# Will this change to a Trainium2 kernel pass its check?

The kernel runs 3 model parts in a row (ast, owsm, falcon3) on the 8 cores of one Trainium2 chip. It is written with Tile and Bass and kept as a source tree under src/, which a build step joins into one file. The check builds it, runs it in the instruction-level simulator with the race detector on, and compares the outputs with a reference. The source before the change passes.

## The change

~~~diff
--- a/src/ast/attend.py
+++ b/src/ast/attend.py
@@ -22,7 +22,9 @@
         out, mixed, root = sent(a)[part(h)[0], :, h // 2, :], mixed.rearrange("p (c t) -> p c t", c=8), root.rearrange("p (c t) -> p c t", c=8)
         done.append(s.dve.step(nc.vector.tensor_tensor(out, mixed, root, ALU.mult)))
         return done[-1]
-    Pipeline(s, tiles, part, finish).run({1: lambda: s.pe.wait(*project.values(s, l, relayed))})
+    values = project.Values(s, l, relayed)
+    values.part(0)
+    Pipeline(s, tiles, lambda t: t % 2 == 1, part, finish).run({1: lambda: values.part(1), 2: lambda: values.part(2), 3: values.ready})
     arrived, free = s.exchange.scatter(f"scatter_a{l}", got(a), sent(a), "R p s b t -> s p b (R t)", [done[-1]])
     s.free.give("send", free)
     return arrived
--- a/src/ast/config.py
+++ b/src/ast/config.py
@@ -1,8 +1,8 @@
 LAYERS, D, KT, FF = 2, 768, 6, 3072
 Q, HALF = 320, 40
 Q_TILES = ((0, 107), (107, 107), (214, 106))
-LOADS = [("a0up4", "a1qkv"), ("a1up5", "in3")]
+LOADS = [("a0down1", "a1up4"), ("in2", "out1")]
 EXCHANGES = ["gather_a0", "scatter_a0", "gather_a1", "scatter_a1", "y0"]
 TURN_BANKS, OUT_BANKS, BACK_BANKS, UP_BANKS, BIAS_BANK, WARM_BANK = (4, 5), (0, 1), (4, 5), (2, 3, 6, 7), 7, 6
-WARM_NORM, WARM_GATHER, WARM_SCATTER, WARM_FEED = 12, (8, 12), 8, 7
+WARM_NORM, WARM_GATHER, WARM_SCATTER, WARM_FEED = 10, (3, 2), 7, 6
 
--- a/src/ast/project.py
+++ b/src/ast/project.py
@@ -55,21 +55,26 @@
         src = a["hall"][:, 4 * i:4 * i + 4].rearrange("p c (k t) -> p k c t", k=KT)
         mark = s.pool.step(nc.gpsimd.tensor_copy(a["hallk"][:].rearrange("p k (c t) -> p k c t", c=C)[:, :, 4 * i:4 * i + 4], src))
     return mark
-def values(s, l, relayed):
-    nc, a, pe, w = s.nc, s.a, s.pe, s.stream.get(f"a{l}qkv")
-    pe.wait(relayed)
-    marks = []
-    for i, (b, n) in enumerate(((6, 2), (7, 2), (6, 1))):
+class Values:
+    def __init__(self, s, l, relayed):
+        self.s, self.l, self.relayed, self.marks = s, l, relayed, []
+    def part(self, i):
+        s, nc, a, pe = self.s, self.s.nc, self.s.a, self.s.pe
+        b, n, w = (6, 7, 6)[i], (2, 2, 1)[i], s.stream.get(f"a{self.l}qkv")
+        pe.wait(self.relayed)
         s.free.take(pe, of=[b])
         for j in range(n):
             t, out = 128 * (2 * i + j), a.bank(b, 384)[:, 192 * j:192 * j + 192]
             nc.tensor.matmul(out, a["ident"][:, 0:1].broadcast_to([128, 128]), a["vrow"][:], start=True, stop=False)
             for k in range(KT):
                 mm = nc.tensor.matmul(out, a["hallk"][:, k, t:t + 128], w[:, k, 384:576], start=False, stop=k == KT - 1)
+        used = pe.step(mm)
         line, copy = ((s.act, nc.scalar.copy), (s.dve, nc.vector.tensor_copy), (s.act, nc.scalar.copy))[i]
-        line.wait(pe.step(mm))
-        marks.append(line.step(copy(a["v"][:, 2 * i:2 * i + n, :].rearrange("p j c -> p (j c)"), a.bank(b, 192 * n))))
-        s.free.give(b, marks[-1])
-    s.stream.done(f"a{l}qkv", pe.last())
-    return marks
+        line.wait(used)
+        self.marks.append(line.step(copy(a["v"][:, 2 * i:2 * i + n, :].rearrange("p j c -> p (j c)"), a.bank(b, 192 * n))))
+        s.free.give(b, self.marks[-1])
+        if i == 2:
+            s.stream.done(f"a{self.l}qkv", used)
+    def ready(self):
+        self.s.pe.wait(*self.marks)
 
--- a/src/common/attention.py
+++ b/src/common/attention.py
@@ -5,7 +5,8 @@
     def __init__(self, q, k, v, nq, group, mix, root, ready, bias=None):
         self.q, self.k, self.v, self.nq, self.group, self.mix, self.root, self.ready, self.bias = q, k, v, nq, group, mix, root, ready, bias
 class Pipeline:
-    def __init__(self, s, tiles, part, finish):
+    def __init__(self, s, tiles, on_dve, part, finish):
+        self.on_dve, self.open = on_dve, []
         self.s, self.nc, self.tiles, self.part, self.finish = s, s.nc, tiles, part, finish
         self.top, self.exp, self.root, self.turned, self.copied, self.mixed = ([None] * len(tiles) for _ in range(6))
     def small(self, t, kind):
@@ -42,7 +43,7 @@
         self.turned[t] = s.pe.step(mm)
         s.dve.wait(self.exp[t])
         self.root[t] = s.dve.step(nc.vector.reciprocal(s.a["roots"][0:n, t:t + 1], self.small(t, 1)))
-        line = s.dve if t % 3 == 2 else s.act
+        line = s.dve if self.on_dve(t) else s.act
         line.wait(self.turned[t], *([self.mixed[t - 2]] if t >= 2 else []))
         copy = nc.scalar.copy if line is s.act else nc.vector.tensor_copy
         self.copied[t] = line.step(copy(s.a["probt"][:, t % 2, :, 0:n], out))
@@ -62,10 +63,8 @@
             mm = nc.tensor.matmul(s.a.bank(b, 512)[:, at:at + x.nq], x.v(j), s.a["probt"][:, t % 2, j, 0:x.nq], start=j == 0, stop=j == 4)
         self.mixed[t] = s.pe.step(mm)
         if t + 1 == len(self.tiles) or self.tiles[t + 1].group != x.group:
-            done = self.close(x, self.mixed[t], rooted if len(banks) == 2 else self.mixed[t])
-            for b in banks:
-                s.free.give(b, done)
-    def close(self, x, mixed, rooted):
+            self.open.append((x, self.mixed[t], rooted if len(banks) == 2 else self.mixed[t], banks))
+    def close(self, x, mixed, rooted, banks):
         s, g = self.s, x.group
         rows, n = self.part(g)
         b, at = x.root
@@ -74,17 +73,20 @@
         s.free.take(s.act, of=[("rootb", g % 2)])
         s.dve.wait(s.act.step(self.nc.scalar.copy(root, s.a.bank(b, 512)[rows, at + x.nq - n:at + x.nq])), mixed)
         done = self.finish(g, s.a.bank(x.mix[0], n)[rows], root)
-        s.free.give(("rootb", g % 2), done)
-        return done
+        for name in (("rootb", g % 2), *banks):
+            s.free.give(name, done)
     def run(self, hooks):
         n = len(self.tiles)
         for t in range(n + 3):
             if t < n:
                 self.scores(t)
+            while self.open:
+                self.close(*self.open.pop())
             if t in hooks:
                 hooks[t]()
             if 0 <= t - 2 < n:
                 self.turn(t - 2)
             if 0 <= t - 3 < n:
                 self.mix(t - 3)
+        self.close(*self.open.pop())
 
--- a/src/common/stream.py
+++ b/src/common/stream.py
@@ -2,15 +2,15 @@
 from src.common.order import Loads
 LANES = 3
 class Piece:
-    def __init__(self, name, shape, parts):
-        self.name, self.shape, self.parts = name, shape, parts
+    def __init__(self, name, shape, parts, late=False):
+        self.name, self.shape, self.parts, self.late = name, shape, parts, late
         self.bytes = arena.size(shape, arena.BF)
 class Stream:
     def __init__(self, tc, sp, pe, touch, pieces):
         self.nc, self.sp, self.pe, self.touch, self.pieces = tc.nc, sp, pe, touch, pieces
         self.lanes = [Loads(tc, f"lane{i}") for i in range(LANES)]
         self.index = {p.name: i for i, p in enumerate(pieces)}
-        self.next, self.limit, self.gates, self.used, self.tile, self.landed = 0, 0, {}, [], {}, {}
+        self.next, self.limit, self.gates, self.marks, self.used, self.tile, self.landed = 0, 0, {}, {}, [], {}, {}
         at, live = arena.RING, []
         for i, p in enumerate(pieces):
             if at + p.bytes > arena.END:
@@ -36,6 +36,11 @@
             line.wait(self.landed[name])
         return self.touch(self.tile[name])
     def done(self, name, mark):
-        self.used += [mark] * (self.index[name] + 1 - len(self.used))
+        last = self.index[name]
+        for i in range(len(self.used), last + 1):
+            if i == last or not self.pieces[i].late:
+                self.marks.setdefault(i, mark)
+        while len(self.used) in self.marks:
+            self.used.append(max([self.marks[len(self.used)], *self.used[-1:]], key=lambda m: m[1]))
         self.run()
 
--- a/src/owsm/attend.py
+++ b/src/owsm/attend.py
@@ -18,7 +18,8 @@
     def finish(g, mixed, root):
         t = 1 + 128 * (g % 5)
         return s.dve.step(nc.vector.tensor_tensor(a["mixn"][part(g)[0], t:t + 128], mixed, root, ALU.mult))
-    Pipeline(s, tiles, part, finish).run({1: lambda: s.pe.wait(*project.values(s, relayed))} | hooks)
+    values = project.Values(s, relayed)
+    Pipeline(s, tiles, lambda t: t % 3 != 0, part, finish).run({0: lambda: values.part(0), 1: lambda: values.part(1), 3: values.ready} | hooks)
     m = a["mixn"][:]
     windows = bass.AP(tensor=m.tensor, offset=m.offset, ap=[list(m.ap[0]), [T, 8], [1, WIN]])
     recv = a["recv"][:].rearrange("p (r t) -> p r t", r=8)[:, :, 0:WIN]
--- a/src/owsm/config.py
+++ b/src/owsm/config.py
@@ -1,11 +1,11 @@
 D, KT, XT = 1024, 8, 6
 TAPS, MERGE_TAPS = 5, 3
 WIN, EDGE = 82, 3
-LOADS = ("oqkv", "merge1", "up1")
+LOADS = ("mdown2", "fdown3")
 EXCHANGES = ["gather_o", "edges", "scatter_o"]
 TURN_BANKS, UNIT_BANKS, GATE_BANKS, UNIT_TURN_BANKS, BIAS_BANK = (4, 5), (2, 3), (0, 1), (6, 7), 7
 CONV_BANKS, LOC_BANKS, ATT_BANKS, MERGE_BANKS = (0, 1), (2, 3), (4, 5), ((6, 7), (0, 1))
 FLIP_BANKS = (2, 3)
 SUM_BANKS, BACK_BANKS, UP_BANKS, WARM_BANK = (2, 3), (4, 5), (0, 1, 6, 7), 4
-WARM_NORM, WARM_MLP = 12, 7
+WARM_NORM, WARM_MLP = 9, 6
 
--- a/src/owsm/layer.py
+++ b/src/owsm/layer.py
@@ -1,9 +1,8 @@
 from src.owsm import attend, edges, local, merge, mlp, norm, output, project, unit
 from src.owsm.config import LOADS
 def attention(s, after, clean, y0):
-    s.stream.allow(LOADS[0], *after)
     got, hloc = norm.run(s, after)
-    s.stream.allow(LOADS[1], got)
+    s.stream.allow(LOADS[0], got)
     x_ready = norm.residual(s, after)
     folded, biases = project.prepare(s)
     cleared = project.clear(s)
@@ -17,7 +16,7 @@
     s.dve.wait(clean, s.toeplitz)
     extended = []
     arrived = attend.run(s, ready, relayed, {6: lambda: extended.append(edges.extend(s, edges_got))})
-    s.stream.allow(LOADS[2], arrived)
+    s.stream.allow(LOADS[1], arrived)
     y0.arrive()
     return arrived, extended[0], x_ready
 def branches(s, arrived, extended, x_ready, taps):
--- a/src/owsm/plan.py
+++ b/src/owsm/plan.py
@@ -9,7 +9,7 @@
     return [Piece(f"{name}{i}", [128, 4, 1024], [(ALL, src[:, i])]) for i in order]
 def pieces(ins):
     qkv = [((ALL, i), ins["owsm_w_" + n][:, :].rearrange("(k p) n -> p k n", p=128)) for i, n in enumerate("qkv")]
-    return (by_columns(ins, "in", "in", (2, 3, 0, 1)) + [Piece("oqkv", [128, 3, 8, 128], qkv)] + by_columns(ins, "out", "out", range(2))
+    return ([Piece("oqkv", [128, 3, 8, 128], qkv, late=True)] + by_columns(ins, "in", "in", (2, 3, 0, 1)) + by_columns(ins, "out", "out", range(2))
             + by_columns(ins, "oo", "o", range(2)) + by_rows(ins, "merge", "merge", (2, 3, 0, 1)) + by_columns(ins, "mup", "mup", range(4))
             + by_rows(ins, "mdown", "mdown", range(4)))
 def rows(ins):
--- a/src/owsm/project.py
+++ b/src/owsm/project.py
@@ -51,20 +51,25 @@
         src = a["hall"][:, 4 * i:4 * i + 4].rearrange("p c (k t) -> p k c t", k=XT)
         mark = s.pool.step(nc.gpsimd.tensor_copy(a["hallk"][:].rearrange("p k (c t) -> p k c t", c=C)[:, :, 4 * i:4 * i + 4], src))
     return mark
-def values(s, relayed):
-    nc, a, pe, w = s.nc, s.a, s.pe, s.stream.get("oqkv")
-    pe.wait(relayed)
-    marks = []
-    for b, j0, n in ((6, 0, 4), (7, 4, 1)):
+class Values:
+    def __init__(self, s, relayed):
+        self.s, self.relayed, self.marks = s, relayed, []
+    def part(self, i):
+        s, nc, a, pe = self.s, self.s.nc, self.s.a, self.s.pe
+        (b, j0, n), w = ((6, 0, 4), (7, 4, 1))[i], s.stream.get("oqkv")
+        pe.wait(self.relayed)
         s.free.take(pe, of=[b])
         for j in range(n):
             t, out = 128 * (j0 + j), a.bank(b, 512)[:, 128 * j:128 * j + 128]
             nc.tensor.matmul(out, a["ident"][:, 0:1].broadcast_to([128, 128]), a["vrow"][:, 0:128], start=True, stop=False)
             for k in range(XT):
                 mm = nc.tensor.matmul(out, a["hallk"][:, k, t:t + 128], w[:, V, k, :], start=False, stop=k == XT - 1)
-        s.act.wait(pe.step(mm))
-        marks.append(s.act.step(nc.scalar.copy(a["v"][:, j0:j0 + n, 0:128], a.bank(b, 128 * n).rearrange("p (j f) -> p j f", j=n))))
-        s.free.give(b, marks[-1])
-    s.stream.done("oqkv", pe.last())
-    return marks
+        used = pe.step(mm)
+        s.act.wait(used)
+        self.marks.append(s.act.step(nc.scalar.copy(a["v"][:, j0:j0 + n, 0:128], a.bank(b, 128 * n).rearrange("p (j f) -> p j f", j=n))))
+        s.free.give(b, self.marks[-1])
+        if i == 1:
+            s.stream.done("oqkv", used)
+    def ready(self):
+        self.s.pe.wait(*self.marks)
 
--- a/src/schedule.py
+++ b/src/schedule.py
@@ -72,7 +72,6 @@
             mark = owsm_layer.branches(s, *marks, made)
         with section(s, "hidden", [y1.done()]):
             got = falcon_norm.send(s, mark)
-            s.stream.allow("fdown3", got)
             y1.send([got])
             res = down.residual(s, y1.rows, y1.got)
             hid = hidden.run(s, falcon_norm.gain(s, got))
~~~

## Review

The diff reorders streamed pieces, adds late marks and defers Pipeline.close. The question here: how does stream.py place pieces in the ring, gate each load, and consume the used list?

~~~text
$ cat -n src/common/stream.py | sed -n '1,60p'
1	from src.common import arena
2	from src.common.order import Loads
3	LANES = 3
4	class Piece:
5	    def __init__(self, name, shape, parts):
6	        self.name, self.shape, self.parts = name, shape, parts
7	        self.bytes = arena.size(shape, arena.BF)
8	class Stream:
9	    def __init__(self, tc, sp, pe, touch, pieces):
10	        self.nc, self.sp, self.pe, self.touch, self.pieces = tc.nc, sp, pe, touch, pieces
11	        self.lanes = [Loads(tc, f"lane{i}") for i in range(LANES)]
12	        self.index = {p.name: i for i, p in enumerate(pieces)}
13	        self.next, self.limit, self.gates, self.used, self.tile, self.landed = 0, 0, {}, [], {}, {}
14	        at, live = arena.RING, []
15	        for i, p in enumerate(pieces):
16	            if at + p.bytes > arena.END:
17	                at = arena.RING
18	            p.at, at = at, at + p.bytes
19	            p.need = max((j + 1 for j, q in live if q.at < p.at + p.bytes and p.at < q.at + q.bytes), default=0)
20	            live = [(j, q) for j, q in live if j >= p.need] + [(i, p)]
21	    def allow(self, last, *marks):
22	        self.gates[self.limit] = marks
23	        self.limit = self.index[last] + 1
24	        self.run()
25	    def run(self):
26	        while self.next < self.limit and self.pieces[self.next].need <= len(self.used):
27	            p, lane = self.pieces[self.next], self.lanes[self.next % LANES]
28	            self.sp.wait(lane.all(), *self.gates.pop(self.next, ()), *self.used[p.need - 1:p.need] if p.need else ())
29	            t = self.tile[p.name] = self.touch(self.nc.alloc_sbuf_tensor_at("w_" + p.name, p.shape, arena.BF, offset=p.at))
30	            for where, src in p.parts:
31	                lane.start(self.nc.sync.dma_start(out=t[where], in_=src))
32	            self.landed[p.name] = lane.all()
33	            self.next += 1
34	    def get(self, name, *lines):
35	        for line in lines or (self.pe,):
36	            line.wait(self.landed[name])
37	        return self.touch(self.tile[name])
38	    def done(self, name, mark):
39	        self.used += [mark] * (self.index[name] + 1 - len(self.used))
40	        self.run()
~~~

Stream places pieces one after another from arena.RING, wraps at arena.END, and starts piece i only when used reaches its need and i is below limit. Question: which pieces does the owsm plan list, with which shapes and parts?

~~~text
$ cat -n src/owsm/plan.py | sed -n '1,50p'
1	from src.common.stream import Piece
2	from src.owsm.config import MERGE_TAPS, TAPS
3	ALL = slice(None)
4	def by_columns(ins, name, key, order):
5	    src = ins["owsm_w_" + key][:, :].rearrange("(k p) n -> p k n", p=128)
6	    return [Piece(f"{name}{i}", [128, 8, 512], [(ALL, src[:, :, 512 * i:512 * i + 512])]) for i in order]
7	def by_rows(ins, name, key, order):
8	    src = ins["owsm_w_" + key][:, :].rearrange("(i k p) n -> p i k n", p=128, k=4)
9	    return [Piece(f"{name}{i}", [128, 4, 1024], [(ALL, src[:, i])]) for i in order]
10	def pieces(ins):
11	    qkv = [((ALL, i), ins["owsm_w_" + n][:, :].rearrange("(k p) n -> p k n", p=128)) for i, n in enumerate("qkv")]
12	    return (by_columns(ins, "in", "in", (2, 3, 0, 1)) + [Piece("oqkv", [128, 3, 8, 128], qkv)] + by_columns(ins, "out", "out", range(2))
13	            + by_columns(ins, "oo", "o", range(2)) + by_rows(ins, "merge", "merge", (2, 3, 0, 1)) + by_columns(ins, "mup", "mup", range(4))
14	            + by_rows(ins, "mdown", "mdown", range(4)))
15	def rows(ins):
16	    out, r = [], 10
17	    for n in ("in", "mup", "o", "out", "merge", "mdown"):
18	        src = ins["owsm_b_" + n][:].rearrange("(r f) -> r f", f=1024)
19	        out.append((r, ["b_" + n], src.shape[0], src, 0))
20	        r += src.shape[0]
21	    return out
22	def projection_rows(ins):
23	    return [(2, ["b_" + n], 1, ins["owsm_b_" + n][:].rearrange("(r f) -> r f", r=1), 128 * i) for i, n in enumerate("qkv")]
24	def columns(ins):
25	    return [([n], ins["owsm_" + n][:].rearrange("(k f) -> k f", f=128)) for n in ("g_a", "b_a", "g_g", "b_g", "g_s", "b_s", "g_m", "b_m")]
26	BIAS16 = ("b_a", 8)
27	def taps(ins):
28	    return [([f"tap{j}" for j in range(TAPS)], ins["owsm_taps"][:, :].rearrange("j (k f) -> (j k) f", f=128))]
29	def merge_taps(ins):
30	    return [([f"mtap{j}" for j in range(MERGE_TAPS)], ins["owsm_merge_taps"][:, :].rearrange("j (k f) -> (j k) f", f=128))]
~~~

The owsm order now starts with oqkv, in2, in3, in0, in1, out0, out1. Question: where do arena.RING and arena.END lie, and which tensors lie near the ring?

~~~text
$ cat -n src/common/arena.py | sed -n '1,70p'
1	from concourse import mybir
2	BF, F32 = mybir.dt.bfloat16, mybir.dt.float32
3	BASE, END = 16512, 229344
4	P, T, C = 128, 80, 8
5	def size(shape, dtype):
6	    n = 1
7	    for d in shape[1:]:
8	        n *= d
9	    return -(-n * (2 if dtype == BF else 4) // 32) * 32
10	def plan(entries, at):
11	    out = {}
12	    for name, shape, dtype in entries:
13	        out[name] = (at, shape, dtype)
14	        at += size(shape, dtype)
15	    return out, at
16	FIXED, AT = plan([
17	    ("ident", [P, P], BF), ("flip", [P, P], BF), ("cols", [P, 384], F32), ("cols16", [P, 32], BF), ("rows", [P, 1024], BF), ("qrows", [P, 640], BF),
18	    ("stats", [P, 64], F32), ("small", [P, 64], F32), ("roots", [P, 16], BF), ("rootb", [P, 2, 320], BF), ("biases", [P, 16], F32), ("x", [P, 1024], F32), ("y_bf", [P, 1024], BF),
19	    ("xhat", [P, 1024], BF), ("xmine", [P, 8 * T], BF), ("hmine", [P, 8, T], BF), ("yt", [P, 8, T], BF), ("hall", [P, C, 6 * T], BF), ("send", [P, 672], BF),
20	    ("recv", [P, C * 84], BF), ("vrow", [P, 192], BF), ("hidt", [P, 24, T], BF), ("spare", [P, 640], BF),
21	], BASE)
22	ATTEND, ATTEND_END = plan([
23	    ("hallk", [P, 6, C * T], BF), ("qt", [P, 2, 640], BF), ("kt", [P, 2, 640], BF), ("v", [P, 5, 192], BF), ("prob", [P, 3, 640], BF), ("probt", [P, 2, 5, P], BF),
24	], AT)
25	OWSM, OWSM_END = plan([
26	    ("hloc", [P, 8, T], BF), ("aext", [P, 8, 82], BF), ("uext", [P, 8, 86], BF), ("edge", [P, 2, 40], BF), ("edges", [P, 10, 2, 40], BF),
27	    ("valid", [P, 96], BF), ("pick", [P, 2, 96], BF), ("gated", [P, 8, 82], BF), ("pair", [P, 16, 82], BF), ("merged", [P, 16, T], BF),
28	    ("taps", [P, 40, P], BF), ("mtaps", [P, 48, P], BF),
29	], ATTEND_END)
30	OVER = [
31	    plan([("raw", [P, 2, P], F32)], FIXED["hidt"][0]), plan([("u32", [P, 1024], F32)], FIXED["hidt"][0]), plan([("biased", [P, 2, 640], F32)], FIXED["hidt"][0]),
32	    plan([("mixn", [P, 672], BF)], FIXED["send"][0]), plan([("toeplitz", [P, 2, 1152], BF)], OWSM["pair"][0]), plan([("hankel", [P, 2, 1152], BF)], OWSM["mtaps"][0] + 7680),
33	    plan([("stage", [P, 3, P], BF)], OWSM["gated"][0]),
34	    plan([("fall", [P, C, 8 * T], BF), ("fh", [P, 16, 96], BF), ("fsilu", [P, 2, 384], F32), ("fhid", [P, 8, 96], BF)], ATTEND["hallk"][0]),
35	    plan([("fpart", [P, 2048], BF), ("fgot", [P, C, 256], BF), ("fres", [P, 256], BF), ("ffin", [P, 256], BF), ("fout", [P, C, 256], BF)], OWSM["taps"][0]),
36	]
37	RING = OWSM_END
38	PLAN = FIXED | ATTEND | OWSM
39	for over, _ in OVER:
40	    PLAN = PLAN | over
41	assert FIXED["hidt"][0] + size([P, 1280], F32) <= AT and OVER[-2][1] <= ATTEND_END and OVER[-1][1] <= OWSM_END
42	class Arena:
43	    def __init__(self, tc):
44	        self.nc = tc.nc
45	        self.slab = self.nc.alloc_sbuf_tensor("arena", [P, (END - self.nc.sbuf_base) // 2 - 64], BF)
46	        self.psum = self.nc.alloc_psum_tensor("banks", [P, 8, 512], F32)
47	        self.t = {name: self.nc.alloc_sbuf_tensor_at(name, shape, dtype, offset=at) for name, (at, shape, dtype) in PLAN.items()}
48	        self.touched = {}
49	    def __getitem__(self, name):
50	        return self.touch(self.t[name])
51	    def touch(self, tensor):
52	        return self.touched.setdefault(tensor.name, tensor)
53	    def bank(self, b, width, n=1):
54	        return self.psum[:, b:b + n, 0:width] if n > 1 else self.psum[:, b, 0:width]
55	    def bank_bf(self, b, width):
56	        return self.psum[:, b, 0:width // 2].bitcast(BF)
~~~

The ring runs from OWSM_END to 229344. Question: in which order does the schedule run layers, sections, exchanges and allow calls?

~~~text
$ cat -n src/schedule.py | sed -n '1,80p'
1	from src.ast import config as ast_config
2	from src.ast import layer as ast_layer
3	from src.ast import plan as ast_plan
4	from src.common import setup
5	from src.common.arena import BF, T
6	from src.common.exchange import CORES, Exchange
7	from src.common.section import section
8	from src.common.state import State
9	from src.common.stream import Stream
10	from src.falcon3 import config as falcon_config
11	from src.falcon3 import down, hidden
12	from src.falcon3 import norm as falcon_norm
13	from src.falcon3 import plan as falcon_plan
14	from src.owsm import config as owsm_config
15	from src.owsm import edges
16	from src.owsm import layer as owsm_layer
17	from src.owsm import plan as owsm_plan
18	from src.owsm import positions
19	from src.owsm import taps
20	class Result:
21	    def __init__(self, s, name, width):
22	        self.s, self.name, self.width = s, name, width
23	        self.rows, self.home = s.nc.dram_tensor(name, [640, width], BF), s.tc.alloc_semaphore(name + "_home")
24	    def send(self, after):
25	        self.got, gone = self.s.exchange.gather(self.name, self.rows[:, :], self.s.a["y_bf"][0:T, 0:self.width], "R t d -> S (R t) d", after)
26	        self.s.free.give("y_bf", gone)
27	    def arrive(self):
28	        self.s.pool.wait(self.got)
29	        self.s.nc.gpsimd.drain().then_inc(self.home, 1)
30	    def done(self):
31	        return self.home, 1, [self.rows[:, :]]
32	    def store(self, out):
33	        for i in range(2):
34	            c = slice(self.width // 2 * i, self.width // 2 * (i + 1))
35	            self.s.nc.sync.dma_start(out=out[:, c], in_=self.rows[:, c])
36	def ast(s):
37	    marks, x = setup.begin(s), s.a["y_bf"][0:T, 0:768]
38	    clean, made, hankel = [], [], []
39	    def columns():
40	        for i, c in enumerate(s.cols[1:]):
41	            c.turn(s.ident, ast_config.TURN_BANKS[i])
42	        clean.append(edges.clear(s))
43	    def diagonals(l):
44	        if l == 0:
45	            hankel.append(positions.load(s))
46	        made.append(taps.build(s, l, ast_config.LAYERS))
47	    def bias():
48	        s.toeplitz = positions.flip(s, hankel[0])
49	    def nothing():
50	        pass
51	    for l in range(ast_config.LAYERS):
52	        others = [bias if l else lambda: setup.rest(s), nothing if l else columns, lambda: diagonals(l)]
53	        marks = ast_layer.run(s, l, x, marks, others)
54	        x = s.a["x"][0:T, 0:768]
55	    return marks, made[-1], clean[0]
56	def run(tc, ins, outs):
57	    s = State(tc, ins, outs)
58	    nc, a = s.nc, s.a
59	    y0, y1 = Result(s, "y0", 768), Result(s, "y1", 1024)
60	    names = ast_config.EXCHANGES + owsm_config.EXCHANGES + falcon_config.EXCHANGES
61	    shared = [a[n][:] for n in ("hall", "recv", "edges", "fall", "fgot", "fout")] + [y0.rows[:, :], y1.rows[:, :]]
62	    with nc.allow_low_precision("bf16 matmul operands"), tc.collective(replica_groups=CORES, shared_outs=shared, sems=2 * len(names)) as handle:
63	        s.exchange = Exchange(s, handle, names)
64	        pieces = ast_plan.pieces(ins) + owsm_plan.pieces(ins) + falcon_plan.pieces(ins)
65	        s.stream = Stream(tc, s.sp, s.pe, a.touch, pieces)
66	        with section(s, "ast"):
67	            mark, made, clean = ast(s)
68	        with section(s, "owsm", [y0.done()]):
69	            marks = owsm_layer.attention(s, mark, clean, y0)
70	        y0.store(outs[0])
71	        with section(s, "branches"):
72	            mark = owsm_layer.branches(s, *marks, made)
73	        with section(s, "hidden", [y1.done()]):
74	            got = falcon_norm.send(s, mark)
75	            s.stream.allow("fdown3", got)
76	            y1.send([got])
77	            res = down.residual(s, y1.rows, y1.got)
78	            hid = hidden.run(s, falcon_norm.gain(s, got))
79	            y1.arrive()
80	        y1.store(outs[1])
~~~

The changed Pipeline defers close and gives banks later. Question: in what order did scores, turn, mix and close take and give banks before the change?

~~~text
$ cat -n src/common/attention.py | sed -n '1,80p'
1	from concourse import mybir
2	ALU, ACT, AX = mybir.AluOpType, mybir.ActivationFunctionType, mybir.AxisListType
3	SCORES, TURN, MIX = ((0, 1), (2, 3)), (4, 5), (6, 7)
4	class Tile:
5	    def __init__(self, q, k, v, nq, group, mix, root, ready, bias=None):
6	        self.q, self.k, self.v, self.nq, self.group, self.mix, self.root, self.ready, self.bias = q, k, v, nq, group, mix, root, ready, bias
7	class Pipeline:
8	    def __init__(self, s, tiles, part, finish):
9	        self.s, self.nc, self.tiles, self.part, self.finish = s, s.nc, tiles, part, finish
10	        self.top, self.exp, self.root, self.turned, self.copied, self.mixed = ([None] * len(tiles) for _ in range(6))
11	    def small(self, t, kind):
12	        n = self.tiles[t].nq
13	        return self.s.a["small"][0:n, 3 * t + kind:3 * t + kind + 1]
14	    def prob(self, t):
15	        return self.s.a["prob"][0:self.tiles[t].nq, t % 3]
16	    def scores(self, t):
17	        s, nc, x = self.s, self.nc, self.tiles[t]
18	        s.pe.wait(*x.ready)
19	        s.free.take(s.pe, of=SCORES[t % 2])
20	        out = s.a.bank(SCORES[t % 2][0], 320, 2)[0:x.nq]
21	        for i in range(2):
22	            mm = nc.tensor.matmul(out[:, i, :], x.q, x.k[:, 320 * i:320 * i + 320], start=True, stop=True)
23	        s.dve.wait(s.pe.step(mm), *([self.exp[t - 2]] if x.bias is not None and t >= 2 else []))
24	        if x.bias is None:
25	            src, sign = out, 1.0
26	            self.top[t] = s.dve.step(nc.vector.tensor_reduce(self.small(t, 0), out, AX.XY, ALU.max, negate=True))
27	        else:
28	            src, sign = s.a["biased"][0:x.nq, t % 2, :].rearrange("q (i r) -> q i r", i=2), -1.0
29	            bias = x.bias.rearrange("q (i r) -> q i r", i=2)
30	            self.top[t] = s.dve.step(nc.vector.tensor_tensor_reduce(src, out, bias, -1.0, 3.0e38, ALU.add, ALU.min, self.small(t, 0)))
31	        s.act.wait(self.top[t], *([self.turned[t - 3]] if t >= 3 else []))
32	        self.exp[t] = s.act.step(nc.scalar.activation(self.prob(t).rearrange("q (i r) -> q i r", i=2), src, ACT.Exp, bias=self.small(t, 0), scale=sign, accum_out=self.small(t, 1)))
33	        for b in SCORES[t % 2]:
34	            s.free.give(b, self.exp[t] if x.bias is None else self.top[t])
35	    def turn(self, t):
36	        s, nc, n, b = self.s, self.nc, self.tiles[t].nq, TURN[t % 2]
37	        s.pe.wait(self.exp[t])
38	        s.free.take(s.pe, of=[b])
39	        out = s.a.bank_bf(b, 640).rearrange("p (j q) -> p j q", j=5)[:, :, 0:n]
40	        for j in range(5):
41	            mm = nc.tensor.transpose(out[:, j, :], self.prob(t)[:, 128 * j:128 * j + 128], s.a["ident"][0:n, 0:n])
42	        self.turned[t] = s.pe.step(mm)
43	        s.dve.wait(self.exp[t])
44	        self.root[t] = s.dve.step(nc.vector.reciprocal(s.a["roots"][0:n, t:t + 1], self.small(t, 1)))
45	        line = s.dve if t % 3 == 2 else s.act
46	        line.wait(self.turned[t], *([self.mixed[t - 2]] if t >= 2 else []))
47	        copy = nc.scalar.copy if line is s.act else nc.vector.tensor_copy
48	        self.copied[t] = line.step(copy(s.a["probt"][:, t % 2, :, 0:n], out))
49	        s.free.give(b, self.copied[t])
50	    def mix(self, t):
51	        s, nc, x = self.s, self.nc, self.tiles[t]
52	        banks = sorted({x.mix[0], x.root[0]})
53	        if t == 0 or self.tiles[t - 1].group != x.group:
54	            s.free.take(s.pe, of=banks)
55	        s.pe.wait(self.root[t])
56	        b, at = x.root
57	        mm = nc.tensor.matmul(s.a.bank(b, 512)[:, at:at + x.nq], s.a["roots"][0:x.nq, t:t + 1].broadcast_to([x.nq, 128]), s.a["ident"][0:x.nq, 0:x.nq], start=True, stop=True)
58	        rooted = s.pe.step(mm)
59	        s.pe.wait(self.copied[t])
60	        b, at = x.mix
61	        for j in range(5):
62	            mm = nc.tensor.matmul(s.a.bank(b, 512)[:, at:at + x.nq], x.v(j), s.a["probt"][:, t % 2, j, 0:x.nq], start=j == 0, stop=j == 4)
63	        self.mixed[t] = s.pe.step(mm)
64	        if t + 1 == len(self.tiles) or self.tiles[t + 1].group != x.group:
65	            done = self.close(x, self.mixed[t], rooted if len(banks) == 2 else self.mixed[t])
66	            for b in banks:
67	                s.free.give(b, done)
68	    def close(self, x, mixed, rooted):
69	        s, g = self.s, x.group
70	        rows, n = self.part(g)
71	        b, at = x.root
72	        root = s.a["rootb"][rows, g % 2, 0:n]
73	        s.act.wait(rooted)
74	        s.free.take(s.act, of=[("rootb", g % 2)])
75	        s.dve.wait(s.act.step(self.nc.scalar.copy(root, s.a.bank(b, 512)[rows, at + x.nq - n:at + x.nq])), mixed)
76	        done = self.finish(g, s.a.bank(x.mix[0], n)[rows], root)
77	        s.free.give(("rootb", g % 2), done)
78	        return done
79	    def run(self, hooks):
80	        n = len(self.tiles)
~~~

The hooks of the ast Pipeline change from one at 1 to three at 1, 2 and 3. Question: what tiles, mix banks and root banks does src/ast/attend.py define?

~~~text
$ cat -n src/ast/attend.py | sed -n '1,40p'
1	from concourse import mybir
2	from src.ast import project
3	from src.ast.config import Q, Q_TILES
4	from src.common.attention import MIX, Pipeline, Tile
5	ALU = mybir.AluOpType
6	def sent(a):
7	    return a["send"][:, 0:640].rearrange("p (s b t) -> p s b t", s=8, b=2)
8	def got(a):
9	    return a["recv"][:, 0:640].rearrange("p (b c) -> p b c", b=2)
10	def run(s, l, ready, relayed):
11	    nc, a = s.nc, s.a
12	    tiles = []
13	    for h in range(3):
14	        b, off, v0 = (0, Q * h, 0) if h < 2 else (1, 0, 64)
15	        for lo, n in Q_TILES:
16	            tiles.append(Tile(a["qt"][:, b, off + lo:off + lo + n], a["kt"][:, b, :], lambda j, v0=v0: a["v"][:, j, v0:v0 + 128], n, h, (MIX[0], lo), (MIX[1], lo), ready[b]))
17	    s.free.take(s.dve, of=["send"])
18	    done = []
19	    def part(h):
20	        return slice(0, 64) if h == 0 else slice(64, 128), Q
21	    def finish(h, mixed, root):
22	        out, mixed, root = sent(a)[part(h)[0], :, h // 2, :], mixed.rearrange("p (c t) -> p c t", c=8), root.rearrange("p (c t) -> p c t", c=8)
23	        done.append(s.dve.step(nc.vector.tensor_tensor(out, mixed, root, ALU.mult)))
24	        return done[-1]
25	    Pipeline(s, tiles, part, finish).run({1: lambda: s.pe.wait(*project.values(s, l, relayed))})
26	    arrived, free = s.exchange.scatter(f"scatter_a{l}", got(a), sent(a), "R p s b t -> s p b (R t)", [done[-1]])
27	    s.free.give("send", free)
28	    return arrived
~~~

The hooks of the owsm Pipeline change as well. Question: what tiles, mix banks, root banks and groups does src/owsm/attend.py define?

~~~text
$ cat -n src/owsm/attend.py | sed -n '1,40p'
1	import concourse.bass as bass
2	from concourse import mybir
3	from src.common.arena import T
4	from src.common.attention import MIX, Pipeline, Tile
5	from src.owsm import project
6	from src.owsm.config import WIN
7	ALU = mybir.AluOpType
8	ROOT = 256
9	def run(s, ready, relayed, hooks):
10	    nc, a = s.nc, s.a
11	    tiles = []
12	    for h in range(2):
13	        for i in range(5):
14	            bias, b = a["toeplitz"][:, h, 512 - 128 * i:1152 - 128 * i], MIX[(5 * h + i) % 2]
15	            tiles.append(Tile(a["qt"][:, h, 128 * i:128 * i + 128], a["kt"][:, 0, :], lambda j: a["v"][:, j, 0:128], 128, 5 * h + i, (b, 0), (b, ROOT), ready, bias))
16	    def part(g):
17	        return slice(64 * (g // 5), 64 * (g // 5) + 64), 128
18	    def finish(g, mixed, root):
19	        t = 1 + 128 * (g % 5)
20	        return s.dve.step(nc.vector.tensor_tensor(a["mixn"][part(g)[0], t:t + 128], mixed, root, ALU.mult))
21	    Pipeline(s, tiles, part, finish).run({1: lambda: s.pe.wait(*project.values(s, relayed))} | hooks)
22	    m = a["mixn"][:]
23	    windows = bass.AP(tensor=m.tensor, offset=m.offset, ap=[list(m.ap[0]), [T, 8], [1, WIN]])
24	    recv = a["recv"][:].rearrange("p (r t) -> p r t", r=8)[:, :, 0:WIN]
25	    return s.exchange.scatter("scatter_o", recv, windows, "R p s t -> s p R t", [s.dve.last()])[0]
~~~

In ast, values.part(0) before the Pipeline and the hooks at 1 and 2 fill v before the first mix at step 3, and used now keeps the larger of two marks by m[1]. The key m[1] depends on what a mark holds. Question: what tuple does a step return, and does a line keep one semaphore for the whole kernel?

~~~text
$ cat -n src/common/order.py | sed -n '1,80p'
1	class Line:
2	    def __init__(self, tc, eng, name):
3	        self.eng, self.sem, self.n, self.seen = eng, tc.alloc_semaphore(name), 0, {}
4	    def step(self, inst):
5	        inst.then_inc(self.sem, 1)
6	        self.n += 1
7	        return self, self.n
8	    def last(self):
9	        return self, self.n
10	    def wait(self, *marks):
11	        for by, n in marks:
12	            if n > self.seen.get(by, 0):
13	                self.eng.wait_ge(by.sem, n)
14	                self.seen[by] = n
15	class Loads:
16	    def __init__(self, tc, name):
17	        self.sem, self.n = tc.alloc_semaphore(name), 0
18	    def start(self, dma):
19	        dma.then_inc(self.sem, 16)
20	        self.n += 16
21	    def all(self):
22	        return self, self.n
23	class Arrival:
24	    def __init__(self, handle):
25	        self.handle, self.sem, self.n = handle, handle.sem, 0
26	    def add(self, n):
27	        self.n += n
28	        return self, self.n
29	class Credits:
30	    def __init__(self):
31	        self.users = {}
32	    def take(self, *lines, of):
33	        for name in of:
34	            marks = self.users.pop(name, ())
35	            for line in lines:
36	                line.wait(*marks)
37	    def give(self, name, *marks):
38	        self.users[name] = [*self.users.get(name, ()), *marks]
~~~

The mark a step returns is (line, count), on the line's one semaphore, whose count only grows. LOADS in the owsm part are consumed in layer.py. Question: what order do unit, attend, norm and the other owsm parts have between the allow calls?

~~~text
$ cat -n src/owsm/layer.py | sed -n '1,50p'
1	from src.owsm import attend, edges, local, merge, mlp, norm, output, project, unit
2	from src.owsm.config import LOADS
3	def attention(s, after, clean, y0):
4	    s.stream.allow(LOADS[0], *after)
5	    got, hloc = norm.run(s, after)
6	    s.stream.allow(LOADS[1], got)
7	    x_ready = norm.residual(s, after)
8	    folded, biases = project.prepare(s)
9	    cleared = project.clear(s)
10	    unit_marks, gate = unit.project(s, hloc)
11	    centred = unit.centre(s, unit_marks)
12	    ready = project.keys_and_queries(s, got, folded, biases, cleared)
13	    relayed = project.relay(s, got)
14	    own = unit.turn(s, centred)
15	    edges_got = edges.gather(s, [*own, gate], clean)
16	    y0.send(after)
17	    s.dve.wait(clean, s.toeplitz)
18	    extended = []
19	    arrived = attend.run(s, ready, relayed, {6: lambda: extended.append(edges.extend(s, edges_got))})
20	    s.stream.allow(LOADS[2], arrived)
21	    y0.arrive()
22	    return arrived, extended[0], x_ready
23	def branches(s, arrived, extended, x_ready, taps):
24	    loc = local.run(s, extended, taps)
25	    att = output.run(s, arrived)
26	    return mlp.run(s, merge.run(s, att, loc, x_ready))
~~~

Question: in which exact order do the ast pieces stand in src/ast/plan.py?

~~~text
$ cat -n src/ast/plan.py | sed -n '1,20p'
1	from src.ast.config import D, FF, KT, LAYERS
2	from src.common.stream import Piece
3	ALL = slice(None)
4	def pieces(ins):
5	    out = []
6	    for l in range(LAYERS):
7	        parts = [((ALL, ALL, slice(192 * i, 192 * i + 192)), ins["ast_w_" + n][l].rearrange("(k p) n -> p k n", p=128)) for i, n in enumerate("qkv")]
8	        out.append(Piece(f"a{l}qkv", [128, KT, 576], parts))
9	        wo = ins["ast_w_o"][l].rearrange("(g r) n -> r g n", g=4)
10	        out.append(Piece(f"a{l}oA", [128, 4, D], [(ALL, wo[0:128])]))
11	        out.append(Piece(f"a{l}oB", [128, 4, D], [(slice(64, 128), wo[128:192])]))
12	        up = ins["ast_w_up"][l].rearrange("(k p) n -> p k n", p=128)
13	        out += [Piece(f"a{l}up{i}", [128, KT, 512], [(ALL, up[:, :, 512 * i:512 * i + 512])]) for i in range(6)]
14	        down = ins["ast_w_down"][l].rearrange("(i k p) n -> p i k n", p=128, k=4)
15	        out += [Piece(f"a{l}down{i}", [128, 4, D], [(ALL, down[:, i])]) for i in range(6)]
16	    return out
17	def names(n):
18	    return [f"a{l}b_{n}" for l in range(LAYERS)]
19	def rows(ins):
20	    up = ins["ast_b_up"][:, :].rearrange("l (r f) -> (l r) f", f=1024)
~~~

The used list needs PE marks. Question: which engine makes the marks that unit.py hands to done for in2, in3, in0 and in1, and which banks does unit take?

~~~text
$ cat -n src/owsm/unit.py | sed -n '1,70p'
1	from concourse import mybir
2	from src.common import hidden, norm
3	from src.common.arena import T
4	from src.owsm.config import EDGE, GATE_BANKS, KT, UNIT_BANKS, UNIT_TURN_BANKS
5	ALU, ACT = mybir.AluOpType, mybir.ActivationFunctionType
6	def project(s, hloc):
7	    nc, a = s.nc, s.a
8	    s.pe.wait(*hloc)
9	    unit, gate = [], []
10	    for i, b in enumerate(UNIT_BANKS):
11	        w = s.stream.get(f"in{2 + i}")
12	        s.free.take(s.pe, of=[b])
13	        nc.tensor.matmul(a.bank(b, 512)[0:T], s.rows.pick("b_in", T, 1024), s.rows.row("b_in", 1024 + 512 * i, 512), start=True, stop=False)
14	        for k in range(KT):
15	            mm = nc.tensor.matmul(a.bank(b, 512)[0:T], a["hloc"][:, k, :], w[:, k, :], start=False, stop=k == KT - 1)
16	        mark = s.pe.step(mm)
17	        s.stream.done(f"in{2 + i}", mark)
18	        s.act.wait(mark)
19	        unit.append(s.act.step(nc.scalar.activation(a["u32"][0:T, 512 * i:512 * i + 512], a.bank(b, 512)[0:T], ACT.Gelu_apprx_tanh)))
20	        s.free.give(b, unit[-1])
21	    for i, b in enumerate(GATE_BANKS):
22	        w = s.stream.get(f"in{i}")
23	        hidden.open_bank(s, b, "b_in", 512 * i, 4, lambda lo: s.rows.pick("b_in", T, lo))
24	        mark = s.pe.step(hidden.add_tiles(s, b, 4, lambda k, m: w[:, k, 128 * m:128 * m + 128], [a["hloc"][:, k, :] for k in range(KT)]))
25	        s.stream.done(f"in{i}", mark)
26	        s.act.wait(mark)
27	        gate.append(s.act.step(nc.scalar.activation(a["aext"][:, 4 * i:4 * i + 4, 1:T + 1], a.bank(b, 320).rearrange("p (m t) -> p m t", m=4), ACT.Gelu_apprx_tanh)))
28	        s.free.give(b, gate[-1])
29	    s.table("natural_log_exp")
30	    return unit, gate[-1]
31	def centre(s, unit):
32	    u = s.a["u32"][0:T]
33	    root = norm.moments(s, [u[:, 0:512], u[:, 512:1024]], unit)
34	    return norm.centre(s, u, 1024, root)
35	def turn(s, marks):
36	    nc, a, done = s.nc, s.a, [None, None]
37	    for i, (ps, mark) in enumerate(norm.turn(s, UNIT_TURN_BANKS, KT, marks)):
38	        line = (s.dve, s.act)[i]
39	        line.wait(mark)
40	        for k in range(4):
41	            out, g, b = a["uext"][:, 4 * i + k, EDGE:EDGE + T], s.cols[1].col("g_s", 4 * i + k), s.cols[1].col("b_s", 4 * i + k)
42	            if i == 0:
43	                done[i] = s.dve.step(nc.vector.tensor_scalar(out, ps[:, k, :], g, b, ALU.mult, ALU.add))
44	            else:
45	                done[i] = s.act.step(nc.scalar.activation(out, ps[:, k, :], ACT.Identity, bias=b, scale=g))
46	        s.free.give(UNIT_TURN_BANKS[i], done[i])
47	    return done
~~~

The marks that unit.py hands to done come from s.pe. The done marks in falcon3 and the get order in mlp.py likely stay as they are. Question: does the changed kernel pass the check?

## Verdict

1. The change streams oqkv first, marks it late, admits loads earlier, splits values into parts, and defers Pipeline.close.
2. Ring reuse: previously done marked everything up to its index. Now done("in2") skips late oqkv, so used stays at 30 until values.part(1). With the ring from 108192 to 229344, in2 needs 14, mup0 (index 43) needs 30 and mup1 needs 31. Everything up to mup0 can load meanwhile, so no read get is missing. The marks read come from s.pe, whose count never resets, so max keeps the later one, and the WAR wait covers oqkv.
3. Credits: mix appends to open; the next iteration closes it before hooks, turn and the next mix. A group's banks and rootb are therefore given before the next take. Owsm alternates banks 6 and 7; ast reuses both only after close. The last close stands before scatter.
4. Values: the ast parts take banks 6, 7, 6 and the owsm parts 6, 7, each given after its copy; ready waits all marks at step 3, before mix(0).
5. Copies on DVE or ACT still wait turned[t] and mixed[t-2], and PE waits copied.
6. SP order: gates and used marks are emitted before their waits; y0.arrive precedes y0.store, so no cycle appears.
7. The weightiest risk, oqkv overwritten or loads starved, is closed by step 2. Open: done marks in falcon3 and the Tile section rules were not read; both are likely harmless.

Forecast: passes.

## The check

~~~text
tile_stack_ast_owsm_falcon3.py: 44 modules, 1463 lines
Relative error of output 0 in the simulator: 4.431e-03
Relative error of output 1 in the simulator: 5.514e-03
Relative error of output 2 in the simulator: 6.321e-03
1 passed
~~~

## What the pass rests on

The check printed 1 passed, with errors of 4.431e-03, 5.514e-03 and 6.321e-03, so the answer was right; a pass does not show why. The late mark of oqkv seems the choice that carries most. Question: what does the check report when oqkv alone loses late=True and done("in2") counts it as used?

late=True keeps used at 30 until values.part(1) has read oqkv. Without it, done("in2") also records oqkv as used, with the PE mark of in2. mup1 (index 44, need 31, limit 50) then starts; it covers 65536 to 73728 of the ring, and oqkv lies at 67584 to 73728. Its DMA waits for in2 on PE alone, while the DVE gains and the key, query and value matmuls on oqkv are not ordered with it. The kernel should fail on that memory.

~~~diff
--- a/src/owsm/plan.py
+++ b/src/owsm/plan.py
@@ -9,7 +9,7 @@
     return [Piece(f"{name}{i}", [128, 4, 1024], [(ALL, src[:, i])]) for i in order]
 def pieces(ins):
     qkv = [((ALL, i), ins["owsm_w_" + n][:, :].rearrange("(k p) n -> p k n", p=128)) for i, n in enumerate("qkv")]
-    return ([Piece("oqkv", [128, 3, 8, 128], qkv, late=True)] + by_columns(ins, "in", "in", (2, 3, 0, 1)) + by_columns(ins, "out", "out", range(2))
+    return ([Piece("oqkv", [128, 3, 8, 128], qkv)] + by_columns(ins, "in", "in", (2, 3, 0, 1)) + by_columns(ins, "out", "out", range(2))
             + by_columns(ins, "oo", "o", range(2)) + by_rows(ins, "merge", "merge", (2, 3, 0, 1)) + by_columns(ins, "mup", "mup", range(4))
             + by_rows(ins, "mdown", "mdown", range(4)))
 def rows(ins):
~~~

Data race: the run should end with a RaceCondition between the DMA that loads w_mup1 and an access to w_oqkv from the PE matmuls in src/owsm/project.py.

~~~text
tile_stack_ast_owsm_falcon3.py: 44 modules, 1463 lines
E   concourse.bass_interp.WorkerRaceCondition: Worker process crashed during simulation: 1 (exit code 1), 2 (exit code 1), 3 (exit code 1), 4 (exit code 1), 5 (exit code 1), 6 (exit code 1), 7 (exit code 1), 8 (exit code 1)
E   Worker 1 raised bass_rust.RaceCondition: Single-core race (core 0)
E   WRITE(timed_kernel/w_mup1_2431) without proper synchronization with prior op READ(timed_kernel/w_oqkv_1316) which is PE instruction #1439, but this WRITE is only synchronized with PE instructions through #1339. The current op is SDMA packets on HWDGE queue of SP (qSPDynamicHW) engines 0,1,2,3,4,5,6,7,8,9,10,11,12,13,14,15 (#66 on engine 0).
E   Prior Instruction I-2576 :  PE Matmult out=[dt.float32@banks_set+1536:[[4096, 128], [1, 320]]] in=[dt.bfloat16@timed_kernel/hall_111_set+1920:[[3840, 128], [480, 4], [1, 80]], dt.bfloat16@timed_kernel/w_oqkv_1316_set:[[3072, 128], [1, 128]]] start_tensor_calc=True stop_tensor_calc=False tile_size=(128, 128) tile_position=(0, 0)  layer=timed_kernel
E   Current Instruction I-2432 :  SP DMACopy wait:S[pe]>=178 out=[dt.bfloat16@timed_kernel/w_mup1_2431_set:[[4096, 128], [512, 8], [1, 512]]] in=[dt.bfloat16@owsm_w_mup_set+512:[[2048, 128], [262144, 8], [1, 512]]] queue=qSPDynamicHW mode=Copy oob_is_err=True cce_op=AluOpType.bypass single_packet=False ant_dge_precooked=True  update:S[lane2]+=16 layer=timed_kernel
E   Prior READ AP: PhysicalAccessPattern(ap=[[3072, 128], [1, 128]], offset=0, dtype=dt.bfloat16, dynamic_ap_info=None, memref='timed_kernel/w_oqkv_1316', memsetref='timed_kernel/w_oqkv_1316_set', shape_register=None, bass_ap=None)
E   Current WRITE AP: PhysicalAccessPattern(ap=[[4096, 128], [512, 8], [1, 512]], offset=0, dtype=dt.bfloat16, dynamic_ap_info=None, memref='timed_kernel/w_mup1_2431', memsetref='timed_kernel/w_mup1_2431_set', shape_register=None, bass_ap=None)
E   Shadow view of prior READ:893
E   Shadow view of current WRITE:1609
E   Prior Instruction Traceback:
E     File "test_sim_stack_ast_owsm_falcon3.py", line 1161, in test_tile_stack_ast_owsm_falcon3
E       _rtest()
E     File "test_sim_stack_ast_owsm_falcon3.py", line 867, in test_tile_stack_ast_owsm_falcon3
E       _ret = tile_stack_ast_owsm_falcon3_kernel(tc, ins, outs)
E     File "src/main.py:9, in tile_stack_ast_owsm_falcon3_kernel
E       schedule__run(tc, ins, outs)
E     File "src/schedule.py:69, in schedule__run
E       marks = owsm_layer__attention(s, mark, clean, y0)
E     File "src/owsm/layer.py:11, in owsm_layer__attention
E       ready = owsm_project__keys_and_queries(s, got, folded, biases, cleared)
E     File "src/owsm/project.py:34, in owsm_project__keys_and_queries
E       mm = nc.tensor.matmul(a.bank(b, 320), w[:, n, k, :], hall[:, 4 * i:4 * i + 4, k, :], start=k == 0, stop=k == owsm_config__XT - 1)
E   Current Instruction Traceback:
E     File "test_sim_stack_ast_owsm_falcon3.py", line 1161, in test_tile_stack_ast_owsm_falcon3
E       _rtest()
E     File "test_sim_stack_ast_owsm_falcon3.py", line 867, in test_tile_stack_ast_owsm_falcon3
E       _ret = tile_stack_ast_owsm_falcon3_kernel(tc, ins, outs)
E     File "src/main.py:9, in tile_stack_ast_owsm_falcon3_kernel
E       schedule__run(tc, ins, outs)
E     File "src/schedule.py:69, in schedule__run
E       marks = owsm_layer__attention(s, mark, clean, y0)
E     File "src/owsm/layer.py:9, in owsm_layer__attention
E       unit_marks, gate = owsm_unit__project(s, hloc)
E     File "src/owsm/unit.py:17, in owsm_unit__project
E       s.stream.done(f"in{2 + i}", mark)
E     File "src/common/stream.py:45, in done
E       self.run()
E     File "src/common/stream.py:31, in run
E       lane.start(self.nc.sync.dma_start(out=t[where], in_=src))
E   caused by RuntimeError: in instruction I-2432: OpDebugInfo(OpDebugInfoData { op_name: None, tensorizer_id: None, filename: Some("tile_stack_ast_owsm_falcon3.py"), lineno: Some(180), bass_funcname: Some("common_stream__Stream.run"), kernel_name: Some("test_tile_stack_ast_owsm_falcon3:timed_kernel"), 
E   (The other workers' errors are in this exception's `raised`, and on stderr.)
1 failed
~~~

## Why

In src/owsm/plan.py oqkv now stands before in2 but is still read after the in pieces are done. With late=True, Stream.done in src/common/stream.py skips it, so used stays at 30 until values.part(1) has issued the last matmuls on w_oqkv. w_mup1, whose ring bytes overlap it, needs 31. With late=True removed, done("in2") let that load start, and worker 1 raised RaceCondition: the write of w_mup1 was synchronized with PE through #1339, while the read of w_oqkv was PE #1439. The runs do not isolate the deferred close, the split values or the moved limits. In these runs, the check failed where a ring load waited for a PE mark older than a read of the piece it overwrote, and held where the mark followed that piece's last PE read.

Read before the verdict: src/common/stream.py:1-60, src/owsm/plan.py:1-50, src/common/arena.py:1-70, src/schedule.py:1-80, src/common/attention.py:1-80, src/ast/attend.py:1-40, src/owsm/attend.py:1-40, src/common/order.py:1-80, src/owsm/layer.py:1-50, src/ast/plan.py:1-20, src/owsm/unit.py:1-70.
